# Will this change to a Trainium2 kernel pass its check?

The kernel runs 3 model parts in a row (swinl, fnetl, tinyllama) on the 8 cores of one Trainium2 chip. It is written with Tile and Bass and kept as a source tree under src/, which a build step joins into one file. The check builds it, runs it in the instruction-level simulator with the race detector on, and compares the outputs with a reference. The source before the change passes.

## The change

~~~diff
--- a/src/schedule.py
+++ b/src/schedule.py
@@ -65,15 +65,16 @@
     consts.small(k, fnetl_config.EPS)
     k.rank_pool = nc.gpsimd.partition_id()
 def second_loads(k):
-    k.sp.wait(k.at["s2"])
+    k.sp.wait(k.at["s3"])
     k.stream.until("w_dn1")
-    swinl_loads.block(k, k.rank_pool, k.at["s2"])
+    swinl_loads.block(k, k.rank_pool, k.at["s3"])
+    fnetl_loads.channels(k, "cos_d", k.pool_side, k.rank_pool)
 def swinl(k):
     nc = k.nc
     attention.run(k, lambda: second_loads(k))
     k.exchange.send("x_got", k.t["x_got"][:], k.t["x_own"][:], k.at["x_own"], rearrange="R (S b) f -> S (R b) f")
     nc.scalar.preload_act_table(ACT.Gelu_apprx_tanh)
-    fnetl_loads.channels(k, "cos_d", k.pool_side, k.rank_pool)
+    fnetl_loads.channels(k, "sin_d", k.pool_side, k.rank_pool)
     k.stream.pieces(4, k.at["mix_got2_sent"], k.at["x_got_sent"])
     consts.one_hot(k, 7)
     tables.spread(k, 2)
@@ -94,7 +95,6 @@
     ln_mid.transposed(k)
     ln_mid.send(k, "c")
     ln_mid.to_channels(k)
-    fnetl_loads.channels(k, "sin_d", k.pool_side, k.rank_pool)
     warm(k, 14, 7, hot(k, "w_v"))
     ln_mid.send(k, "d", k.at["h2cg"])
     k.stream.pieces(2, k.at["h2cg"], k.at["x1_1"], *(k.at[f"mix_got{m}_sent"] for m in range(3)))
--- a/src/swinl/attention.py
+++ b/src/swinl/attention.py
@@ -99,7 +99,6 @@
     qkv.v_out(k, 0, 6, dve)
     qkv.keys_out(k, 1, 7)
     scores(k, 2)
-    loads()
     row_max(k, 2)
     exp(k, 1)
     transpose(k, 0, 0)
@@ -109,6 +108,7 @@
     qkv.q_out(k, 2, 7, act)
     exp(k, 2)
     scores(k, 3)
+    loads()
     row_max(k, 3)
     qkv.keys(k, 2, 6)
     qkv.keys_out(k, 2, 6)
~~~

## Review

The change moves loads() in src/swinl/attention.py after scores(k, 3), waits on s3 instead of s2, and pulls the cos_d and sin_d loads earlier in src/schedule.py. What does the whole schedule in src/schedule.py look like around these lines?

~~~text
$ cat -n src/schedule.py | sed -n '1,80p'
1	from src import stores
2	from src.common import consts
3	from src.common.kernel import Kernel
4	from src.common.types import ACT
5	from src.common.warm import warm
6	from src.fnetl import config as fnetl_config
7	from src.fnetl import fourier
8	from src.fnetl import loads as fnetl_loads
9	from src.fnetl import mlp as fnetl_mlp
10	from src.fnetl import plan as fnetl_plan
11	from src.fnetl import tables, tokens
12	from src.swinl import attention, ln_in, ln_mid
13	from src.swinl import loads as swinl_loads
14	from src.swinl import mix, mlp, oproj
15	from src.swinl import plan as swinl_plan
16	from src.tinyllama import down, gate_up, inputs
17	from src.tinyllama import loads as tiny_loads
18	from src.tinyllama import plan as tiny_plan
19	def run(tc, ins, outs):
20	    k = Kernel(tc, ins)
21	    k.put_dram(swinl_plan.DRAM)
22	    for plan in (consts.PLAN, swinl_plan.PLAN, fnetl_plan.PLAN, tiny_plan.PLAN):
23	        k.put(plan)
24	    done = {}
25	    with tc.tile_critical(name="stack", done=done):
26	        start(k)
27	        swinl(k)
28	        fnetl(k)
29	        tinyllama(k)
30	        k.close(done, stores.arrivals(k))
31	    stores.run(k, outs)
32	def hot(k, name="w_up1"):
33	    return k.t[name][:].rearrange("p k c -> p (k c)")[:, :512]
34	def start(k):
35	    nc, t = k.nc, k.t
36	    for loads in (
37	        swinl_loads.stream(k),
38	        swinl_loads.stream_out(k),
39	        swinl_loads.stream_mlp(k),
40	        fnetl_loads.stream_tables(k),
41	        fnetl_loads.stream(k),
42	        tiny_loads.stream_gate_up(k),
43	        tiny_loads.stream_down(k),
44	    ):
45	        k.stream.add(loads)
46	    nc.scalar.preload_act_table(ACT.Exp)
47	    swinl_loads.small(k)
48	    k.stream.until("w_k1")
49	    swinl_loads.tables(k, k.sp_side, 1, 2)
50	    swinl_loads.small_late(k)
51	    fnetl_loads.small(k)
52	    tiny_loads.small(k)
53	    k.stream.until("w_v1")
54	    consts.first(k)
55	    k.pe.wait(k.at["ident"])
56	    warm(k, 46, 7, t["ident"], 128)
57	    ln_in.normalize(k)
58	    ln_in.columns(k)
59	    warm(k, 8, 7, t["ident"], 128)
60	    consts.reversal(k)
61	    k.at["v_ones"] = k.pool.mark(nc.gpsimd.memset(t["v"][:, :, :, 32:33], 1.0))
62	    nc.gpsimd.remote_dma_hostgen_rebase()
63	    ln_in.transposed(k)
64	    consts.windows(k)
65	    consts.small(k, fnetl_config.EPS)
66	    k.rank_pool = nc.gpsimd.partition_id()
67	def second_loads(k):
68	    k.sp.wait(k.at["s2"])
69	    k.stream.until("w_dn1")
70	    swinl_loads.block(k, k.rank_pool, k.at["s2"])
71	def swinl(k):
72	    nc = k.nc
73	    attention.run(k, lambda: second_loads(k))
74	    k.exchange.send("x_got", k.t["x_got"][:], k.t["x_own"][:], k.at["x_own"], rearrange="R (S b) f -> S (R b) f")
75	    nc.scalar.preload_act_table(ACT.Gelu_apprx_tanh)
76	    fnetl_loads.channels(k, "cos_d", k.pool_side, k.rank_pool)
77	    k.stream.pieces(4, k.at["mix_got2_sent"], k.at["x_got_sent"])
78	    consts.one_hot(k, 7)
79	    tables.spread(k, 2)
80	    consts.mean8(k, 3)
~~~

The listing shows second_loads waiting on SP for s2, streaming through w_dn1, then calling swinl_loads.block with rank_pool; cos_d loads follow the x_got exchange. What order does src/swinl/attention.py emit around loads(), scores and the marks s2 and s3?

~~~text
$ cat -n src/swinl/attention.py | sed -n '1,80p'
1	import concourse.bass as bass
2	from src.common.lanes import copy
3	from src.common.types import ACT, AX, BF16, OP
4	from src.common.warm import warm
5	from src.swinl import mix, qkv
6	from src.swinl.config import SCORES, SUMS, TRANSPOSED, VW
7	def bias(k, p):
8	    nc, t = k.nc, k.t
9	    b0, m = SCORES[p % 2], p // 2
10	    k.take(b0, b0 + 1)
11	    k.pe.wait(k.at["flip"], k.at[f"vtab{m}"])
12	    out = k.arena.bank(b0, 2).rearrange("p (j s c) -> p j s c", j=2, s=2)
13	    for j in range(2):
14	        i = 32 * ((2 * p + j) % 4)
15	        v = t["vtab"][i : i + 32, m, :]
16	        for c in range(4):
17	            over = bass.AP(v.tensor, v.offset + 32 * (3 - c), [v.ap[0], [128, 2], [1, 256]])
18	            nc.tensor.matmul(out[32 * c : 32 * c + 32, j], lhsT=t["flip"][i : i + 32, :], rhs=over, start=True, stop=False, skip_group_check=True)
19	def dots(k, p):
20	    nc, t = k.nc, k.t
21	    m = p // 2
22	    k.pe.wait(k.at[f"q{m}"], k.at[f"k{m}"])
23	    out = k.arena.bank(SCORES[p % 2], 2).rearrange("p (j s c) -> p j s c", j=2, s=2)
24	    for j in range(2):
25	        i = 32 * ((2 * p + j) % 4)
26	        for slot in range(2):
27	            q = t["qT"][i : i + 32, m, 128 * (1 - slot) : 128 * (2 - slot)]
28	            inst = nc.tensor.matmul(out[:, j, slot], lhsT=q, rhs=t["kT"][i : i + 32, m, :], start=False, stop=True, skip_group_check=True)
29	    k.at[f"s{p}"] = k.pe.mark(inst)
30	def scores(k, p):
31	    bias(k, p)
32	    dots(k, p)
33	def row_max(k, p):
34	    nc, t = k.nc, k.t
35	    s = k.arena.bank(SCORES[p % 2], 2).rearrange("p (j c) -> p j c", c=256)
36	    k.dve.wait(k.at[f"s{p}"])
37	    k.at[f"mx{p}"] = k.dve.mark(nc.vector.tensor_reduce(out=t["mx"][:, p, :], in_=s, axis=AX.X, op=OP.max, negate=True))
38	def exp(k, p, part=(0, 1, 2, 3)):
39	    nc, t = k.nc, k.t
40	    b0 = SCORES[p % 2]
41	    s = k.arena.bank(b0, 2).rearrange("p (j c) -> p j c", c=256)
42	    k.act.wait(k.at[f"mx{p}"], *([k.at[f"tr{p - 2}_1"]] if p > 1 else []))
43	    for j in part:
44	        inst = nc.scalar.activation(t["p"][:, p % 2, j, :], s[:, j, :], ACT.Exp, bias=t["mx"][:, p, j : j + 1])
45	        if j % 2:
46	            k.at[f"p{p}_{j // 2}"] = k.act.mark(inst)
47	    if 3 in part:
48	        k.give([k.at[f"p{p}_1"]], b0, b0 + 1)
49	def transpose(k, p, j):
50	    nc, t, bank = k.nc, k.t, TRANSPOSED[p][j]
51	    if j == 0 or bank != TRANSPOSED[p][0]:
52	        k.take(bank)
53	    out = k.arena.bank(bank, dtype=BF16).rearrange("p (j c) -> p j c", c=128)
54	    k.pe.wait(k.at[f"p{p}_{j}"])
55	    for kt in range(2):
56	        for slot in range(2):
57	            inst = nc.tensor.transpose(out[:, 4 * j + 2 * kt + slot, :], t["p"][:, p % 2, 2 * j + slot, 128 * kt : 128 * kt + 128], t["ident"][:])
58	    k.at[f"tr{p}_{j}"] = k.pe.mark(inst)
59	def copy_out(k, p, *lanes):
60	    done, n = [], 8 // len(lanes)
61	    for j, lane in enumerate(lanes):
62	        bank, part = TRANSPOSED[p][j], slice(n * j, n * j + n)
63	        lane.wait(k.at[f"tr{p}_{j if len(lanes) > 1 else 1}"], *([k.at[f"av{p - 4}"]] if p > 3 else []))
64	        done.append(copy(k, lane, k.t["pT"][:, p % 4, part], k.arena.bank(bank, dtype=BF16).rearrange("p (j c) -> p j c", c=128)[:, part]))
65	        k.give(done[-1:], bank)
66	    k.at[f"pT{p}"] = done
67	def values(k, p):
68	    nc, t = k.nc, k.t
69	    m = p // 2
70	    if p % 2 == 0:
71	        k.take(SUMS[m])
72	    k.pe.wait(k.at[f"v{m}"], k.at["v_ones"])
73	    out = k.arena.bank(SUMS[m])[:, : 8 * VW].rearrange("p (s h c) -> p s h c", s=2, c=VW)
74	    for j in range(2):
75	        h = 2 * p + j
76	        k.pe.wait(k.at[f"pT{p}"][j if len(k.at[f"pT{p}"]) > 1 else 0])
77	        for slot in range(2):
78	            for kt in range(2):
79	                inst = nc.tensor.matmul(out[:, slot, h % 4, :], lhsT=t["pT"][:, p % 4, 4 * j + 2 * kt + slot, :], rhs=t["v"][:, kt, h, :], start=kt == 0, stop=kt == 1)
80	    k.at[f"av{p}"] = k.pe.mark(inst)
~~~

The listing of src/schedule.py left open what order the body of attention.run uses. What do the later lines of src/swinl/attention.py emit before and after loads(), and which marks do they set?

~~~text
$ cat -n src/swinl/attention.py | sed -n '81,160p'
81	def run(k, loads):
82	    dve, act = k.dve, k.act
83	    qkv.q(k, 0, 4)
84	    qkv.q_out(k, 0, 4, dve)
85	    qkv.keys(k, 0, 5)
86	    qkv.keys_out(k, 0, 5)
87	    bias(k, 0)
88	    bias(k, 1)
89	    dots(k, 0)
90	    dots(k, 1)
91	    row_max(k, 0)
92	    row_max(k, 1)
93	    exp(k, 0)
94	    qkv.v(k, 0, 6)
95	    qkv.q(k, 1, 4)
96	    qkv.keys(k, 1, 7)
97	    warm(k, 2, 5, k.t["w_q"][:].rearrange("p k c -> p (k c)")[:, :512])
98	    qkv.q_out(k, 1, 4, dve)
99	    qkv.v_out(k, 0, 6, dve)
100	    qkv.keys_out(k, 1, 7)
101	    scores(k, 2)
102	    loads()
103	    row_max(k, 2)
104	    exp(k, 1)
105	    transpose(k, 0, 0)
106	    transpose(k, 0, 1)
107	    copy_out(k, 0, dve)
108	    qkv.q(k, 2, 7)
109	    qkv.q_out(k, 2, 7, act)
110	    exp(k, 2)
111	    scores(k, 3)
112	    row_max(k, 3)
113	    qkv.keys(k, 2, 6)
114	    qkv.keys_out(k, 2, 6)
115	    transpose(k, 1, 0)
116	    transpose(k, 1, 1)
117	    copy_out(k, 1, dve)
118	    exp(k, 3)
119	    scores(k, 4)
120	    row_max(k, 4)
121	    transpose(k, 2, 0)
122	    transpose(k, 2, 1)
123	    copy_out(k, 2, dve)
124	    qkv.v(k, 1, 7)
125	    scores(k, 5)
126	    row_max(k, 5)
127	    exp(k, 4)
128	    qkv.v_out(k, 1, 7, act)
129	    values(k, 0)
130	    values(k, 1)
131	    transpose(k, 3, 0)
132	    transpose(k, 3, 1)
133	    exp(k, 5)
134	    copy_out(k, 3, dve)
135	    mix.divide(k, 0)
136	    transpose(k, 4, 0)
137	    transpose(k, 4, 1)
138	    copy_out(k, 4, dve)
139	    qkv.v(k, 2, 7)
140	    qkv.v_out(k, 2, 7, act)
141	    transpose(k, 5, 0)
142	    values(k, 2)
143	    values(k, 3)
144	    transpose(k, 5, 1)
145	    copy_out(k, 5, dve, act)
146	    mix.divide(k, 1)
147	    values(k, 4)
148	    values(k, 5)
149	    mix.divide(k, 2)
~~~

The lines show s3 is set at line 111, before the new loads() place, so the key exists; cos_d and sin_d come from channels in src/fnetl/loads.py. What does channels load, into which tile, with what waits?

~~~text
$ cat -n src/fnetl/loads.py | sed -n '1,60p'
1	import concourse.bass as bass
2	from src.fnetl.config import NORM_ROWS
3	from src.swinl.loads import runs, tiled
4	def stream_tables(k):
5	    return [(name, k.t["t_rows"][:, j], tiled(k.ins["fnetl_" + name])) for j, name in enumerate(("cos_t", "sin_t"))]
6	def stream(k):
7	    return [("w_up2", k.t["w_up2"][:], tiled(k.ins["fnetl_w_m0up"])), ("w_dn2", k.t["w_dn2"][:], runs(k.ins["fnetl_w_m0down"]))]
8	def channels(k, name, side, rank):
9	    i = ("cos_d", "sin_d").index(name)
10	    rows = lambda j: k.ins["fnetl_" + name][bass.ds(rank * 16 + 128 * j, 16), :]
11	    k.at[name] = side.load([(k.t["cs"][16 * j : 16 * j + 16, i, :], rows(j)) for j in range(8)])
12	def small(k):
13	    names = ["fnetl_" + n for n in (*NORM_ROWS, "b_m0down")]
14	    parts = [(k.t["rows2"][:, i, :], k.ins[n].rearrange("(h c) -> h c", c=128)) for i, n in enumerate(names)]
15	    parts.append((k.t["b_up2b"][:], k.ins["fnetl_b_m0up"].rearrange("(p k) -> p k", p=128)))
16	    k.at["rows2"] = k.sp_side.load(parts)
~~~

The lines show channels fills tile cs slot 0 or 1 with eight parts, and passes no wait to side.load. Where in src/ is cs placed, and which plans place other tiles whose bytes could coincide with it?

~~~text
$ grep -rnE '\bcs\b|PLAN|Place|class .*[Pp]lan|def put|def plan' src
src/swinl/plan.py:3:PLAN = [
src/schedule.py:22:    for plan in (consts.PLAN, swinl_plan.PLAN, fnetl_plan.PLAN, tiny_plan.PLAN):
src/common/arena.py:24:    def put(self, name, zone, offset, shape, dtype):
src/common/consts.py:2:PLAN = [
src/common/kernel.py:16:    def put(self, plan):
src/common/kernel.py:19:    def put_dram(self, plan):
src/tinyllama/plan.py:2:PLAN = [
src/fnetl/plan.py:2:PLAN = [
src/fnetl/plan.py:3:    ("cs", "w_dft", 0, [128, 2, 1024], BF16),
src/fnetl/loads.py:11:    k.at[name] = side.load([(k.t["cs"][16 * j : 16 * j + 16, i, :], rows(j)) for j in range(8)])
src/fnetl/fourier.py:54:            inst = nc.tensor.matmul(k.arena.bank(b0 + n), lhsT=t["pq"][:, j, 128 * a : 128 * a + 128], rhs=t["cs"][:, j, 512 * n : 512 * n + 512], start=j == 0, stop=j == 1)
~~~

The list shows cs sits in zone w_dft at offset 0 with shape 128 by 2 by 1024 in BF16, in src/fnetl/plan.py line 3. The same list names src/swinl/plan.py as another plan. Which swinl tiles share the zones used by cs, and at which offsets?

~~~text
$ cat -n src/swinl/plan.py | sed -n '1,80p'
1	from src.common.types import BF16, F32
2	DRAM = [("y0g", [768, 768], BF16)]
3	PLAN = [
4	    ("w_q", "w_in", 0, [128, 6, 384], BF16),
5	    ("w_k", "w_in", 4608, [128, 6, 384], BF16),
6	    ("w_v", "w_in", 9216, [128, 6, 384], BF16),
7	    ("vtab", "w_in", 13824, [128, 3, 480], BF16),
8	    ("w_o", "w_o", 0, [128, 6, 768], BF16),
9	    ("w_up1", "w_mlp1", 0, [128, 6, 384], BF16),
10	    ("w_dn1", "w_mlp1", 4608, [128, 3, 768], BF16),
11	    ("colb", "const", 1152, [128, 48], BF16),
12	    ("rows", "const", 1248, [6, 128], BF16),
13	    ("cols", "const", 1504, [128, 60], F32),
14	    ("b_o", "const", 1760, [1, 768], BF16),
15	    ("b_dn1", "const", 3296, [1, 768], BF16),
16	    ("st1", "const", 4832, [128, 2, 12], F32),
17	    ("mv1", "const", 4928, [128, 2, 4], F32),
18	    ("mx", "const", 4960, [128, 6, 4], F32),
19	    ("rs", "const", 5056, [128, 3, 8], F32),
20	    ("st2", "const", 5152, [128, 12], F32),
21	    ("mv2", "const", 5216, [128, 4], F32),
22	    ("xw", "w_in", 16704, [128, 2, 768], BF16),
23	    ("p", "w_in", 19776, [128, 2, 4, 256], BF16),
24	    ("xn", "w_l3", 0, [128, 2, 768], BF16),
25	    ("hT", "w_l3", 3072, [128, 6, 256], BF16),
26	    ("qT", "w_l3", 6144, [128, 3, 256], BF16),
27	    ("kT", "w_l3", 7680, [128, 3, 256], BF16),
28	    ("v", "w_l3", 9216, [128, 2, 12, 33], BF16),
29	    ("pT", "w_l3", 25088, [128, 4, 8, 128], BF16),
30	    ("mix", "w_l3", 14912, [128, 3, 2, 128], BF16),
31	    ("mix_got", "w_l3", 17984, [128, 3, 2, 128], BF16),
32	    ("mixT", "w_l3", 19520, [128, 2, 3, 4, 32], BF16),
33	    ("x_own", "w_l3", 33280, [128, 768], BF16),
34	    ("x_got", "w_l3", 21056, [128, 768], BF16),
35	    ("b_v", "w_l3", 24128, [1, 384], BF16),
36	    ("x1", "x2", 0, [128, 768], F32),
37	    ("xn2", "x2", 3072, [128, 768], BF16),
38	    ("y0", "x2", 4608, [128, 768], BF16),
39	    ("h2c", "x2", 6144, [128, 6, 48], BF16),
40	    ("h2d", "x2", 6720, [128, 6, 48], BF16),
41	    ("h2e", "x2", 7296, [128, 6, 32], BF16),
42	    ("h2cg", "w_l3", 45056, [128, 8, 6, 48], BF16),
43	    ("hidc", "w_l3", 49664, [128, 3, 3, 128], BF16),
44	    ("partc", "w_l3", 51968, [128, 6, 384], BF16),
45	    ("redc", "w_l3", 56576, [128, 6, 384], BF16),
46	    ("h2dg", "w_in", 0, [128, 8, 6, 48], BF16),
47	    ("hidd", "w_in", 4608, [128, 3, 3, 128], BF16),
48	    ("partd", "w_in", 6912, [128, 3, 768], BF16),
49	    ("reds", "w_in", 11520, [128, 768], BF16),
50	    ("rede", "w_in", 16128, [128, 2, 768], BF16),
51	    ("h2eg", "w_in", 0, [128, 8, 6, 32], BF16),
52	    ("hide", "x2", 21856, [128, 3, 2, 128], BF16),
53	    ("parte", "w_dft", 27648, [128, 2, 768], BF16),
54	    ("x1c", "w_o", 0, [128, 768], BF16),
55	    ("y0ge", "out", 0, [128, 2, 768], BF16),
56	]
~~~

The plans put cs at w_dft bytes 0 to 4096 (2 times 1024 times 2), and x_own at w_l3 33280 just where pT ends (25088 plus 4 times 8 times 128 times 2). Which tiles in the remaining plans sit in w_dft or w_l3?

~~~text
$ grep -rnE '"(w_dft|w_l3)"' src
src/swinl/plan.py:24:    ("xn", "w_l3", 0, [128, 2, 768], BF16),
src/swinl/plan.py:25:    ("hT", "w_l3", 3072, [128, 6, 256], BF16),
src/swinl/plan.py:26:    ("qT", "w_l3", 6144, [128, 3, 256], BF16),
src/swinl/plan.py:27:    ("kT", "w_l3", 7680, [128, 3, 256], BF16),
src/swinl/plan.py:28:    ("v", "w_l3", 9216, [128, 2, 12, 33], BF16),
src/swinl/plan.py:29:    ("pT", "w_l3", 25088, [128, 4, 8, 128], BF16),
src/swinl/plan.py:30:    ("mix", "w_l3", 14912, [128, 3, 2, 128], BF16),
src/swinl/plan.py:31:    ("mix_got", "w_l3", 17984, [128, 3, 2, 128], BF16),
src/swinl/plan.py:32:    ("mixT", "w_l3", 19520, [128, 2, 3, 4, 32], BF16),
src/swinl/plan.py:33:    ("x_own", "w_l3", 33280, [128, 768], BF16),
src/swinl/plan.py:34:    ("x_got", "w_l3", 21056, [128, 768], BF16),
src/swinl/plan.py:35:    ("b_v", "w_l3", 24128, [1, 384], BF16),
src/swinl/plan.py:42:    ("h2cg", "w_l3", 45056, [128, 8, 6, 48], BF16),
src/swinl/plan.py:43:    ("hidc", "w_l3", 49664, [128, 3, 3, 128], BF16),
src/swinl/plan.py:44:    ("partc", "w_l3", 51968, [128, 6, 384], BF16),
src/swinl/plan.py:45:    ("redc", "w_l3", 56576, [128, 6, 384], BF16),
src/swinl/plan.py:53:    ("parte", "w_dft", 27648, [128, 2, 768], BF16),
src/common/arena.py:7:    "w_dft": 32768,
src/common/arena.py:9:    "w_l3": 69632,
src/tinyllama/plan.py:3:    ("w_gate", "w_l3", 0, [128, 16, 704], BF16),
src/tinyllama/plan.py:4:    ("w_up3", "w_l3", 22528, [128, 16, 704], BF16),
src/tinyllama/plan.py:5:    ("w_dn3", "w_l3", 45056, [128, 6, 2048], BF16),
src/tinyllama/plan.py:9:    ("rms_own", "w_dft", 32320, [128, 2], F32),
src/tinyllama/plan.py:10:    ("rms", "w_dft", 32352, [128, 2], F32),
src/tinyllama/plan.py:11:    ("square", "w_dft", 32384, [128, 128], BF16),
src/tinyllama/plan.py:12:    ("hT3", "w_dft", 0, [128, 16, 128], BF16),
src/tinyllama/plan.py:13:    ("th", "w_dft", 4096, [128, 704], F32),
src/tinyllama/plan.py:14:    ("hid3", "w_dft", 6912, [128, 704], BF16),
src/tinyllama/plan.py:18:    ("gated", "w_dft", 8704, [128, 704], F32),
src/fnetl/plan.py:3:    ("cs", "w_dft", 0, [128, 2, 1024], BF16),
src/fnetl/plan.py:4:    ("tT", "w_dft", 4096, [128, 3, 2, 384], BF16),
src/fnetl/plan.py:5:    ("t_rows", "w_dft", 8704, [128, 2, 3, 384], BF16),
src/fnetl/plan.py:12:    ("x1o", "w_dft", 30528, [128, 3, 96], BF16),
src/fnetl/plan.py:13:    ("xs", "w_dft", 29184, [128, 3, 128], BF16),
src/fnetl/plan.py:14:    ("pq", "w_dft", 27648, [128, 2, 384], BF16),
src/fnetl/plan.py:17:    ("red2", "w_dft", 13312, [128, 3, 1024], BF16),
src/fnetl/plan.py:21:    ("st3", "w_dft", 32128, [128, 3, 6], F32),
src/fnetl/plan.py:22:    ("mv3", "w_dft", 32224, [128, 3, 8], F32),
src/fnetl/plan.py:24:    ("hid2", "w_dft", 8704, [128, 4, 3, 128], BF16),
src/fnetl/plan.py:25:    ("t1", "w_dft", 11776, [128, 3, 128], F32),
(42 lines in all)
~~~

The printed list shows tT starting at w_dft 4096, and hT3 in tinyllama at w_dft 0 as an overlap with cs. What is the stream order, and which names are set before w_v1 and before w_dn1, in src/swinl/loads.py?

~~~text
$ cat -n src/swinl/loads.py | sed -n '1,60p'
1	import concourse.bass as bass
2	from src.swinl.config import COLS, ROWS
3	def runs(src):
4	    return src.rearrange("(p k) n -> p k n", p=128)
5	def tiled(src):
6	    return src.rearrange("(k p) n -> p k n", p=128)
7	def stream(k):
8	    t, ins = k.t, k.ins
9	    x = ins["swinl_x"]
10	    out = [(f"x{i}", t["xw"][:, i, :], x[128 * i : 128 * i + 128, :]) for i in range(2)]
11	    for m, c in enumerate((slice(0, 128), slice(128, 384))):
12	        for n in "qkv":
13	            out.append((f"w_{n}{m}", t["w_" + n][:, :, c], runs(ins["swinl_w_" + n])[:, :, c]))
14	    return out
15	def stream_out(k):
16	    return [("w_o", k.t["w_o"][:], tiled(k.ins["swinl_w_o"]))]
17	def stream_mlp(k):
18	    t, ins = k.t, k.ins
19	    return [("w_up1", t["w_up1"][:], runs(ins["swinl_w_up"])), ("w_dn1", t["w_dn1"][:], runs(ins["swinl_w_down"]))]
20	def tables(k, side, lo, n):
21	    pb = k.ins["swinl_pos_bias"][:, :]
22	    table = lambda i: bass.AP(pb.tensor, pb.offset + 2047 * (4 * lo + i) + 768, [[1, 32], [4 * 2047, n], [1, 480]])
23	    m = side.load([(k.t["vtab"][32 * i : 32 * i + 32, lo : lo + n, :], table(i)) for i in range(4)])
24	    k.at.update({f"vtab{i}": m for i in range(lo, lo + n)})
25	def small(k):
26	    t, ins = k.t, k.ins
27	    rows = [(t["rows"][3 * i : 3 * i + 3, :], ins["swinl_" + n].rearrange("(k p) -> k p", p=128)) for i, n in enumerate(ROWS)]
28	    cols = {n: (t["colb"][:, at : at + ins["swinl_" + n].shape[0] // 128], ins["swinl_" + n].rearrange("(p k) -> p k", p=128)) for n, at in COLS.items()}
29	    rows.append((t["b_v"][:], ins["swinl_b_v"][:].unsqueeze(0)))
30	    k.at["colb_in"] = k.act_side.load([cols["g_a"], cols["b_a"]] + rows)
31	    tables(k, k.act_side, 0, 1)
32	    k.late_cols = [cols[n] for n in ("g_m", "b_m", "b_up")]
33	def block(k, rank, *after):
34	    k.at["x_own"] = k.pool_side.load([(k.t["x_own"][:], k.ins["swinl_x"][bass.ds((rank % 2) * 128, 128), :])], *after)
35	def small_late(k):
36	    t, ins = k.t, k.ins
37	    flat = [(t["b_o"][:], ins["swinl_b_o"][:].unsqueeze(0)), (t["b_dn1"][:], ins["swinl_b_down"][:].unsqueeze(0))]
38	    k.at["colb"] = k.sp_side.load(k.late_cols + flat)
~~~

A hazard is that qkv.q(k, 2, 7), line 108, now stands before loads() and may need a name that loads() issues. Which k.at names do q, keys and v read in src/swinl/qkv.py?

~~~text
$ cat -n src/swinl/qkv.py | sed -n '1,80p'
1	from src.common.lanes import copy
2	from src.common.types import ACT, OP
3	from src.swinl.config import SCALE
4	from src.swinl.ln_in import col
5	ORDER = (0, 4, 1, 2, 5, 3)
6	def project(k, w, m, out, loaded):
7	    nc, t = k.nc, k.t
8	    k.pe.wait(loaded)
9	    for i, kt in enumerate(ORDER):
10	        k.pe.wait(k.at[f"hT{kt}"])
11	        inst = nc.tensor.matmul(out, lhsT=t[w][:, kt, 128 * m : 128 * m + 128], rhs=t["hT"][:, kt, :], start=i == 0, stop=i == 5)
12	    return k.pe.mark(inst)
13	def q(k, m, bank):
14	    k.take(bank)
15	    k.at[f"q_mm{m}"] = project(k, "w_q", m, k.arena.bank(bank)[:, :256], k.at[f"w_q{min(m, 1)}"])
16	def q_out(k, m, bank, lane):
17	    nc, t = k.nc, k.t
18	    pq = k.arena.bank(bank)[:, :256]
19	    lane.wait(k.at[f"q_mm{m}"], k.at["cols_in"])
20	    if lane is k.act:
21	        inst = nc.scalar.activation(t["qT"][:, m, :], pq, ACT.Identity, bias=col(k, "b_qs", m), scale=SCALE)
22	    else:
23	        inst = nc.vector.tensor_scalar(out=t["qT"][:, m, :], in0=pq, scalar1=col(k, "b_q", m), scalar2=SCALE, op0=OP.add, op1=OP.mult)
24	    k.at[f"q{m}"] = lane.mark(inst)
25	    k.give([k.at[f"q{m}"]], bank)
26	def keys(k, m, bank):
27	    k.take(bank)
28	    k.at[f"k_mm{m}"] = project(k, "w_k", m, k.arena.bank(bank)[:, :256], k.at[f"w_k{min(m, 1)}"])
29	def keys_out(k, m, bank):
30	    nc, t = k.nc, k.t
31	    k.act.wait(k.at[f"k_mm{m}"], k.at["cols_in"])
32	    k.at[f"k{m}"] = k.act.mark(nc.scalar.activation(t["kT"][:, m, :], k.arena.bank(bank)[:, :256], ACT.Identity, bias=col(k, "b_k", m)))
33	    k.give([k.at[f"k{m}"]], bank)
34	def v(k, m, bank):
35	    nc, t = k.nc, k.t
36	    k.take(bank)
37	    out = k.arena.bank(bank)[:, :256].rearrange("p (i c) -> p i c", i=2)
38	    k.pe.wait(k.at[f"w_v{min(m, 1)}"], k.at["colb_in"], k.at["ones"])
39	    c = slice(128 * m, 128 * m + 128)
40	    nc.tensor.matmul(out, lhsT=t["ones"][:], rhs=t["b_v"][:, c].unsqueeze(1).to_broadcast([1, 2, 128]), start=True, stop=False, skip_group_check=True)
41	    for kt in range(6):
42	        for i in range(2):
43	            inst = nc.tensor.matmul(out[:, i, :], lhsT=t["hT"][:, kt, 128 * i : 128 * i + 128], rhs=t["w_v"][:, kt, c], start=False, stop=kt == 5, skip_group_check=True)
44	    k.at[f"v_mm{m}"] = k.pe.mark(inst)
45	def v_out(k, m, bank, lane):
46	    lane.wait(k.at[f"v_mm{m}"])
47	    src = k.arena.bank(bank)[:, :256].rearrange("p (i h c) -> p i h c", i=2, c=32)
48	    k.at[f"v{m}"] = copy(k, lane, k.t["v"][:, :, 4 * m : 4 * m + 4, :32], src)
49	    k.give([k.at[f"v{m}"]], bank)
~~~

The lines show every w_q, w_k and w_v name is issued before attention, so the missing-name hazard is closed. The reader of cs is at src/fnetl/fourier.py line 54. What else stands in src/fnetl/fourier.py around that reader, and which tiles in w_dft does it write?

~~~text
$ cat -n src/fnetl/fourier.py | sed -n '1,65p'
1	import concourse.bass as bass
2	from src.common.lanes import copy
3	from src.fnetl.config import OWN
4	X = (2, 3)
5	def block(k, a):
6	    return k.arena.bank(X[a // 2])[:, 128 * (a % 2) : 128 * (a % 2) + 128]
7	def begin(k):
8	    nc, t = k.nc, k.t
9	    k.take(*X)
10	    k.pe.wait(k.at["x1o"], k.at["consts"])
11	    for a in range(3):
12	        for lo, hi in ((0, OWN), (OWN, 128)):
13	            nc.tensor.matmul(block(k, a)[:, lo:hi], lhsT=t["ident"][:], rhs=t["x1o"][:, a, : hi - lo], start=a % 2 == 0 and lo == 0, stop=False, skip_group_check=True)
14	def add(k, i):
15	    nc, t = k.nc, k.t
16	    k.pe.wait(k.at[f"redc{i}"])
17	    one = t["wsel"][:, 128:144]
18	    for j in (2 * i, 2 * i + 1):
19	        for a in range(3):
20	            out, sel = block(k, a)[:, 16 * j : 16 * j + 16], one
21	            if i == 0:
22	                out = bass.AP(out.tensor, out.offset, [out.ap[0], [OWN, 2], [1, 16]])
23	                sel = one.unsqueeze(1).to_broadcast([128, 2, 16])
24	            inst = nc.tensor.matmul(out, lhsT=t["redc"][:, j, 128 * a : 128 * a + 128], rhs=sel, start=False, stop=True, skip_group_check=True)
25	    if i == 2:
26	        m = k.pe.mark(inst)
27	        k.dve.wait(m)
28	        k.act.wait(m)
29	        first = copy(k, k.dve, t["xs"][:, 0:2, :].rearrange("p a c -> p (a c)"), k.arena.bank(X[0])[:, :256])
30	        second = copy(k, k.act, t["xs"][:, 2, :], block(k, 2))
31	        k.give([first], X[0])
32	        k.give([second], X[1])
33	        k.at["xs"] = [first, second]
34	def send_rows(k):
35	    k.exchange.send("xrow", k.t["xrow"][:], k.t["xs"][:], k.at["xs"], rearrange="R (S b) a c -> S b a R c")
36	def positions(k, lo, n, bank, lane):
37	    nc, t = k.nc, k.t
38	    k.take(bank)
39	    k.pe.wait(k.at["xs"], *(k.at[f"tT{a}"] for a in range(3)))
40	    c = slice(128 * lo, 128 * (lo + n))
41	    out = k.arena.bank(bank)[:, : 256 * n].rearrange("p (j c) -> p j c", j=2)
42	    for a in range(3):
43	        inst = nc.tensor.matmul(out, lhsT=t["xs"][:, a, :], rhs=t["tT"][:, a, :, c], start=a == 0, stop=a == 2)
44	    lane.wait(k.pe.mark(inst))
45	    m = copy(k, lane, t["pq"][:, :, c], out)
46	    k.give([m], bank)
47	    k.at.update({f"pq{a}": m for a in range(lo, lo + n)})
48	def channels(k, a, b0, lanes):
49	    nc, t = k.nc, k.t
50	    k.take(b0, b0 + 1)
51	    k.pe.wait(k.at["cos_d"], k.at["sin_d"], k.at[f"pq{a}"])
52	    for j in range(2):
53	        for n in range(2):
54	            inst = nc.tensor.matmul(k.arena.bank(b0 + n), lhsT=t["pq"][:, j, 128 * a : 128 * a + 128], rhs=t["cs"][:, j, 512 * n : 512 * n + 512], start=j == 0, stop=j == 1)
55	            if j:
56	                k.at[f"yf_mm{a}_{n}"] = k.pe.mark(inst)
57	    done = []
58	    for n, lane in enumerate(lanes):
59	        lane.wait(k.at[f"yf_mm{a}_{n}"], k.at["x1o_sent"])
60	        done.append(copy(k, lane, t["part2"][:, a, 512 * n : 512 * n + 512], k.arena.bank(b0 + n)))
61	        k.give([done[n]], b0 + n)
62	    k.at[f"yf_part{a}"] = done
63	def send(k, a, *after):
64	    t = k.t
65	    k.exchange.send(f"yf{a}", t["red2"][:, a, :], t["part2"][:, a, :], k.at[f"yf_part{a}"], *after, rearrange="R (S b) f -> S (R b) f")
~~~

The reader of cs is fourier.channels, line 48, with waits on cos_d and sin_d at line 51. Does src/ free semaphores or use the marks x_own, hT3 or w_dn1 in a way that depends on the order of the moved loads?

~~~text
$ grep -rnE 'free_semaphores|"x_own"|x_got|w_dn1"|"hT3"|"s[0-9]"' src
src/swinl/mix.py:13:    k.exchange.send(f"mix_got{m}", t["mix_got"][:, m], t["mix"][:, m], k.at[f"mix{m}"], rearrange="R (S b) i c -> S (R b) i c")
src/swinl/mix.py:17:    k.pe.wait(k.at[f"mix_got{m}"])
src/swinl/mix.py:20:        inst = nc.tensor.transpose(pt[:, i, :], t["mix_got"][:, m, i, :], t["ident"][:])
src/swinl/mlp.py:33:    k.pe.wait(k.at["w_dn1"], *(k.at[f"hid{batch}{m}"] for m in range(HIDDEN_TILES)))
src/swinl/mlp.py:39:            inst = nc.tensor.matmul(out, lhsT=t["hid" + batch][:, m, i, :], rhs=t["w_dn1"][:, m, 384 * n : 384 * n + 384], start=m == 0, stop=m == 2)
src/swinl/mlp.py:46:    k.pe.wait(k.at["w_dn1"], *(k.at[f"hidc{m}"] for m in range(HIDDEN_TILES)))
src/swinl/mlp.py:53:            inst = nc.tensor.matmul(out, lhsT=t["w_dn1"][:, m, 128 * j : 128 * j + 128], rhs=t["hidc"][:, m].rearrange("p a r -> p (a r)"), start=m == 0, stop=m == 2)
src/swinl/plan.py:10:    ("w_dn1", "w_mlp1", 4608, [128, 3, 768], BF16),
src/swinl/plan.py:31:    ("mix_got", "w_l3", 17984, [128, 3, 2, 128], BF16),
src/swinl/plan.py:33:    ("x_own", "w_l3", 33280, [128, 768], BF16),
src/swinl/plan.py:34:    ("x_got", "w_l3", 21056, [128, 768], BF16),
src/swinl/ln_in.py:49:    k.give([k.at["hT3"]], 0)
src/swinl/loads.py:19:    return [("w_up1", t["w_up1"][:], runs(ins["swinl_w_up"])), ("w_dn1", t["w_dn1"][:], runs(ins["swinl_w_down"]))]
src/swinl/loads.py:34:    k.at["x_own"] = k.pool_side.load([(k.t["x_own"][:], k.ins["swinl_x"][bass.ds((rank % 2) * 128, 128), :])], *after)
src/swinl/oproj.py:23:    k.pe.wait(k.at["x_got"])
src/swinl/oproj.py:25:        nc.tensor.matmul(k.arena.bank(n)[:, :384], lhsT=t["ident"][:], rhs=t["x_got"][:, 384 * n : 384 * n + 384], start=False, stop=False)
src/schedule.py:68:    k.sp.wait(k.at["s2"])
src/schedule.py:69:    k.stream.until("w_dn1")
src/schedule.py:70:    swinl_loads.block(k, k.rank_pool, k.at["s2"])
src/schedule.py:74:    k.exchange.send("x_got", k.t["x_got"][:], k.t["x_own"][:], k.at["x_own"], rearrange="R (S b) f -> S (R b) f")
src/schedule.py:77:    k.stream.pieces(4, k.at["mix_got2_sent"], k.at["x_got_sent"])
src/schedule.py:100:    k.stream.pieces(2, k.at["h2cg"], k.at["x1_1"], *(k.at[f"mix_got{m}_sent"] for m in range(3)))
src/tinyllama/inputs.py:19:        dst = t["hT3"][:, kt, :].rearrange("p (r b) -> p r b", b=16)
src/tinyllama/plan.py:12:    ("hT3", "w_dft", 0, [128, 16, 128], BF16),
src/tinyllama/gate_up.py:16:                inst = nc.tensor.matmul(k.arena.bank(b)[:, : hi - lo], lhsT=t["hT3"][:, kt, :], rhs=t[w][:, kt, lo:hi], start=i == 0, stop=i == 15)
~~~

Those lines show no free_semaphores in src/, and hT3, the overlap with cs, named as dst at src/tinyllama/inputs.py line 19. Which waits stand before the write to it, and do they put it behind the matmuls that read cs?

~~~text
$ cat -n src/tinyllama/inputs.py | sed -n '1,45p'
1	from src.common import norm
2	from src.common.types import ACT, BF16, OP
3	from src.tinyllama.config import EPS
4	ORDER = tuple(range(16))
5	def gain(k, bank):
6	    nc, t = k.nc, k.t
7	    k.take(bank)
8	    k.pe.wait(k.at["g_rows"], k.at["ident"])
9	    pt = k.arena.bank(bank, dtype=BF16)[:, :16]
10	    k.dve.wait(k.pe.mark(nc.tensor.transpose(pt, t["g_rows"][:], t["ident"][:16, :16])))
11	    k.at["g_col"] = k.dve.mark(nc.vector.tensor_copy(t["g_col"][:], pt))
12	    k.give([k.at["g_col"]], bank)
13	def transposed(k):
14	    nc, t = k.nc, k.t
15	    k.dve.wait(k.at["z"], k.at["g_col"], k.at["yf_mm0_1"], k.at["yf_mm1_1"])
16	    for kt in ORDER:
17	        h = kt % 8
18	        src, g = t["xT"][:, 2, :, 16 * h : 16 * h + 16], t["g_col"][:, kt : kt + 1]
19	        dst = t["hT3"][:, kt, :].rearrange("p (r b) -> p r b", b=16)
20	        k.at[f"hT3_{kt}"] = k.dve.mark(nc.vector.tensor_scalar_mul(dst, src, g))
21	def squares(k):
22	    k.act.wait(k.at["y1o2"])
23	    k.at["squares"] = k.act.mark(k.nc.scalar.activation(k.t["square"][:], k.t["y1o"][:, 2, :], ACT.Square, accum_out=k.t["ms"][:, 0:1]))
24	def scale(k, bank):
25	    nc, t = k.nc, k.t
26	    ms, own = t["ms"], t["rms_own"]
27	    k.take(bank)
28	    k.pe.wait(k.at["squares"])
29	    out = k.arena.bank(bank)[:, :1]
30	    m = k.pe.mark(nc.tensor.matmul(out, lhsT=t["mean8"][:], rhs=ms[:, 0:1], start=True, stop=True))
31	    k.dve.wait(m)
32	    m = k.dve.mark(nc.vector.tensor_scalar(out=ms[:, 1:2], in0=out, scalar1=1.0 / 128, scalar2=EPS, op0=OP.mult, op1=OP.add))
33	    k.give([m], bank)
34	    r = norm.rsqrt(k, ms[:, 2:3], ms[:, 1:2], m)
35	    k.dve.wait(r)
36	    k.dve.then(nc.vector.tensor_scalar_mul(own[:, 0:1], ms[:, 2:3], 0.5))
37	    m = k.dve.mark(nc.vector.tensor_tensor(out=own[:, 1:2], in0=ms[:, 2:3], in1=own[:, 0:1], op=OP.mult))
38	    k.exchange.send("rms", t["rms"][:], own[:16, :], m, repeat="R b f -> S (R b) f")
~~~

The lines show hT3 is written only after DVE waits for yf_mm0_1 and yf_mm1_1, the last matmuls that read cs in program order on PE. The fnetl, swinl and tinyllama plans leave cs and x_own without an early sharer.

## Verdict

1. The change moves second_loads behind scores(k, 3), gates SP and the x_own load with s3 instead of s2, and issues cos_d after x_own and sin_d after the x_got send.
2. Missing names: s3 is set in dots, ahead of the new loads() place. w_q, w_k and w_v are streamed until w_v1 in start, so qkv.q(k, 2, 7) finds w_q1. Closed.
3. Blocked order: s3 needs banks, exp and transposes from PE, ACT and DVE, and weights and tables issued earlier. The printed attention lines between the two places call no pool work, and mix sends come later. The added loads carry no wait. Closed.
4. Memory: cs covers w_dft 0 to 4096 (2 x 1024 x 2); tT starts at 4096. The later sharer hT3 is written after DVE waits for yf_mm0_1 and yf_mm1_1. x_own starts at w_l3 33280, where pT ends (25088 + 4 x 8 x 128 x 2). Closed.
5. Readers: fourier.channels waits for both cos_d and sin_d; the x_got send waits for x_own. Closed.
6. The later PE mark s3 implies s2, so SP and pool lose no order.
7. Heaviest risk: pool descriptor capacity or semaphore id choice with the loads and sends reordered. The number of loads is unchanged, but no line read gave a capacity limit, so this stays open and weighs little. Likely passes.

Forecast: passes.

## The check

~~~text
tile_stack_swinl_fnetl_tinyllama.py: 37 modules, 1565 lines
Relative error of output 0 in the simulator: 4.323e-03
Relative error of output 1 in the simulator: 5.455e-03
Relative error of output 2 in the simulator: 6.903e-03
1 passed
~~~

## What the pass rests on

The check passed the changed kernel with errors of 4.323e-03 to 6.903e-03. The change issues the x_own load later, behind s3, still ahead of the x_got send that reads it. Does the check fail once that send no longer waits for the x_own load?

The load in src/swinl/loads.py line 34 writes x_own by a pool DMA, and the x_got send in src/schedule.py reads it. The change starts that load only after s3. Issue order on the pool does not show that the data has landed; the wait for k.at["x_own"], the count of the load's own semaphore, does. Without it nothing printed orders the write before the remote read, so the race detector should report a data race on x_own.

~~~diff
--- a/src/schedule.py
+++ b/src/schedule.py
@@ -72,7 +72,7 @@
 def swinl(k):
     nc = k.nc
     attention.run(k, lambda: second_loads(k))
-    k.exchange.send("x_got", k.t["x_got"][:], k.t["x_own"][:], k.at["x_own"], rearrange="R (S b) f -> S (R b) f")
+    k.exchange.send("x_got", k.t["x_got"][:], k.t["x_own"][:], rearrange="R (S b) f -> S (R b) f")
     nc.scalar.preload_act_table(ACT.Gelu_apprx_tanh)
     fnetl_loads.channels(k, "sin_d", k.pool_side, k.rank_pool)
     k.stream.pieces(4, k.at["mix_got2_sent"], k.at["x_got_sent"])
~~~

The build likely succeeds and the run fails with a data race, RaceCondition, between the DMA write of x_own and the read of x_own by the x_got send on the pool.

~~~text
tile_stack_swinl_fnetl_tinyllama.py: 37 modules, 1565 lines
E   concourse.bass_interp.WorkerRaceCondition: Worker process crashed during simulation: 1 (exit code 1), 2 (exit code 1), 3 (exit code 1), 4 (exit code 1), 5 (exit code 1), 6 (exit code 1), 7 (exit code 1), 8 (exit code 1)
E   Worker 1 raised bass_rust.RaceCondition: Single-core race (core 0)
E   READ(timed_kernel/x_own_137) without proper synchronization with prior op WRITE(timed_kernel/x_own_137) that updates pside_0 to 16, but this READ only waited on pside_0 >= 0. The prior op is SDMA packets on SWDGE queue 0 (qPoolDynamic) engines 0,1,2,3,4,5,6,7,8,9,10,11,12,13,14,15 (#0 on engine 0).
E   Prior Instruction I-562 :  PL DMACopy out=[dt.bfloat16@timed_kernel/x_own_137_set:[[768, 128], [1, 768]], R64[Pool_bcreg0_lo:Pool_bcreg0_hi]] in=[dt.bfloat16@swinl_x_set:R[Pool_tmp_4036][[768, 128], [1, 768]], R64[Pool_bcreg0_lo:Pool_bcreg0_hi]] queue=qPoolDynamic mode=Copy oob_is_err=True cce_op=AluOpType.bypass single_packet=False ant_dge_precooked=False  update:S[pside_0]+=16 layer=timed_kernel
E   Current Instruction I-794 :  PL RemoteDMABroadcastHostgenTriggerAnt out=[dt.bfloat16@timed_kernel/x_got_138_set:[[768, 128], [1, 768]]] in=[dt.bfloat16@timed_kernel/x_own_137_set:[[768, 128], [1, 768]]] contiguous_bytes=1536 remote_sem=134 remote_sem_name=got_3 local_sem_update=SyncUpdate(sync_type='semaphore', id=135, ant_name='sent_3', update_mode='sem-add-imm', update_value=16, update_reg=None) src_stride_d=4194304 src_stride_i=262144 src_stride_j=0 dst_stride_s=4194304 dst_stride_i=262144 dst_stride_j=0 dim_i=16 dim_j=1 dst_shared=False cce=0 cce_dtype=0 replica_group_size=8 port_peer_only=False  layer=timed_kernel
E   Prior WRITE AP: PhysicalAccessPattern(ap=[[768, 128], [1, 768]], offset=0, dtype=dt.bfloat16, dynamic_ap_info=None, memref='timed_kernel/x_own_137', memsetref='timed_kernel/x_own_137_set', shape_register=None, bass_ap=None)
E   Current READ AP: PhysicalAccessPattern(ap=[[768, 16], [1, 768]], offset=0, dtype=dt.bfloat16, dynamic_ap_info=None, memref='timed_kernel/x_own_137', memsetref='timed_kernel/x_own_137_set', shape_register=None, bass_ap=None)
E   Shadow view of prior WRITE:331
E   Shadow view of current READ:558
E   Prior Instruction Traceback:
E     File "test_sim_stack_swinl_fnetl_tinyllama.py", line 1161, in test_tile_stack_swinl_fnetl_tinyllama
E       _rtest()
E     File "test_sim_stack_swinl_fnetl_tinyllama.py", line 867, in test_tile_stack_swinl_fnetl_tinyllama
E       _ret = tile_stack_swinl_fnetl_tinyllama_kernel(tc, ins, outs)
E     File "src/main.py:6, in tile_stack_swinl_fnetl_tinyllama_kernel
E       schedule__run(tc, ins, outs)
E     File "src/schedule.py:27, in schedule__run
E       schedule__swinl(k)
E     File "src/schedule.py:74, in schedule__swinl
E       swinl_attention__run(k, lambda: schedule__second_loads(k))
E     File "src/swinl/attention.py:111, in swinl_attention__run
E       loads()
E     File "src/schedule.py:74, in <lambda>
E       swinl_attention__run(k, lambda: schedule__second_loads(k))
E     File "src/schedule.py:70, in schedule__second_loads
E       swinl_loads__block(k, k.rank_pool, k.at["s3"])
E     File "src/swinl/loads.py:34, in swinl_loads__block
E       k.at["x_own"] = k.pool_side.load([(k.t["x_own"][:], k.ins["swinl_x"][swinl_loads__bass.ds((rank % 2) * 128, 128), :])], *after)
E     File "src/common/stream.py:46, in load
E       self.lane.e.dma_start(out=dst, in_=src).then_inc(sem, 16)
E   Current Instruction Traceback:
E     File "test_sim_stack_swinl_fnetl_tinyllama.py", line 1161, in test_tile_stack_swinl_fnetl_tinyllama
E       _rtest()
E     File "test_sim_stack_swinl_fnetl_tinyllama.py", line 867, in test_tile_stack_swinl_fnetl_tinyllama
E       _ret = tile_stack_swinl_fnetl_tinyllama_kernel(tc, ins, outs)
E     File "src/main.py:6, in tile_stack_swinl_fnetl_tinyllama_kernel
E       schedule__run(tc, ins, outs)
E     File "src/schedule.py:27, in schedule__run
E       schedule__swinl(k)
E     File "src/schedule.py:75, in schedule__swinl
...
E     File "concourse/bass.py", line 830, in remote_dma_broadcast_einops
E   caused by RuntimeError: in instruction I-794: OpDebugInfo(OpDebugInfoData { op_name: None, tensorizer_id: None, filename: Some("tile_stack_swinl_fnetl_tinyllama.py"), lineno: Some(54), bass_funcname: Some("common_exchange__Exchange.send"), kernel_name: Some("test_tile_stack_swinl_fnetl_tinyllama:timed_kernel"), 
E   (The other workers' errors are in this exception's `raised`, and on stderr.)
1 failed
~~~

## Why

The change moves when loads are issued, while the waits of their readers stay. In src/schedule.py the x_got send still waits for k.at["x_own"], the count 16 on the load's semaphore pside_0; src/fnetl/fourier.py line 51 still waits for cos_d and sin_d before the matmuls read cs. The new gate s3 is set by scores(k, 3), just ahead of loads() in src/swinl/attention.py. The changed kernel passed. With the x_own wait removed, worker 1 raised RaceCondition: the send read x_own having waited on pside_0 only for 0. That run isolates the x_own wait; none isolates the waits on cos_d and sin_d, or s3.

In these runs, the x_own load and the x_got send, both issued from the pool, passed with the send's wait on the load's semaphore and raced without it.

Read before the verdict: src/schedule.py:1-80, src/swinl/attention.py:1-80, src/swinl/attention.py:81-160, src/fnetl/loads.py:1-60, src/swinl/plan.py:1-80, src/swinl/loads.py:1-60, src/swinl/qkv.py:1-80, src/fnetl/fourier.py:1-65, src/tinyllama/inputs.py:1-45.
